# Will this change to a Trainium2 kernel pass its check?

The kernel runs 3 model parts in a row (tinystar, lstm, stablelm) on the 8 cores of one Trainium2 chip. It is written with Tile and Bass and kept as a source tree under src/, which a build step joins into one file. The check builds it, runs it in the instruction-level simulator with the race detector on, and compares the outputs with a reference. The source before the change passes.

## The change

~~~diff
--- a/src/duet.py
+++ b/src/duet.py
@@ -1,6 +1,5 @@
 from src.common import norm
 from src.common.order import Section
-from src.common.warm import warm
 from src.lstm import cell, project, start, steps
 from src.stablelm import attend, heads, load, output
 class Duet:
@@ -35,22 +34,17 @@
         heads.turned(s, self.arena, self.c, self.sl)
     def qkv(self, part):
         return lambda s: heads.project(s, self.arena, self.c, self.sl, part)
-    def warm(self, n):
-        def piece(s):
-            warm(s, self.arena, 7, self.c.ident[:], self.ls.w_back[:, 0, :], n)
-            s.done(s.pe, self.c.ident)
-        return piece
     def pieces(self):
         low, high = (0, 1), (2, 3)
         return (
-            (self.pump(2), self.second_drive, self.own_inputs(0), self.turn(2), self.warm(5)),
-            (self.pump(2), self.by_step(2), self.by_step(3), self.own_inputs(1), self.drive(1, low), self.drive(1, high), self.turn(2), self.warm(5)),
-            (self.pump(2), self.by_step(4), self.project(0), self.first_rows, self.turn(3), self.warm(5)),
-            (self.pump(2), self.by_step(5), self.own_inputs(2), self.drive(2, low), self.drive(2, high), self.statistics, self.turn(1), self.warm(5)),
-            (self.pump(2), self.turned, self.by_step(6), self.turn(3), self.warm(5)),
-            (self.pump(2), self.by_step(7), self.own_inputs(3), self.drive(3, low), self.drive(3, high), self.turn(1), self.warm(5)),
-            (self.pump(2), self.qkv(0), self.project(1), self.turn(2), self.warm(5)),
-            (self.pump(2), self.qkv(1), self.project(2), self.turn(2), self.warm(5)),
+            (self.pump(2), self.second_drive, self.own_inputs(0), self.turn(1)),
+            (self.pump(2), self.by_step(2), self.by_step(3), self.own_inputs(1), self.drive(1, low), self.drive(1, high)),
+            (self.pump(2), self.by_step(4), self.project(0), self.first_rows, self.turn(1)),
+            (self.pump(2), self.by_step(5), self.own_inputs(2), self.drive(2, low), self.drive(2, high), self.statistics),
+            (self.pump(2), self.turned, self.by_step(6)),
+            (self.pump(2), self.by_step(7), self.own_inputs(3), self.drive(3, low), self.drive(3, high)),
+            (self.pump(2), self.qkv(0), self.project(1)),
+            (self.pump(2), self.qkv(1), self.project(2)),
         )
     def sends(self):
         ls, sl, gather = self.ls, self.sl, self.exchange.gather
~~~

## Review

The diff removes the warm pieces and lowers or drops the turn pieces in Duet.pieces of src/duet.py. This look reads the file around that hunk: what do turn, pump and warm do, who consumes the pieces, and what follows them?

~~~text
$ cat -n src/duet.py | sed -n '1,80p'
1	from src.common import norm
2	from src.common.order import Section
3	from src.common.warm import warm
4	from src.lstm import cell, project, start, steps
5	from src.stablelm import attend, heads, load, output
6	class Duet:
7	    def __init__(self, lanes, arena, c, ls, sl, keys, stream, exchange):
8	        self.lanes, self.arena, self.c, self.ls, self.sl, self.stream, self.exchange = lanes, arena, c, ls, sl, stream, exchange
9	        self.keys = keys
10	        self.own = [lanes.dma(f"own{i}") for i in range(5)]
11	    def turn(self, n):
12	        return lambda s: self.keys.turn(s, n)
13	    def pump(self, n):
14	        return lambda s: self.stream.pump(s, n)
15	    def drive(self, i, quarters, step=(0, 1)):
16	        return lambda s: cell.drive(s, self.arena, self.c, self.ls, i, quarters, step)
17	    def second_drive(self, s):
18	        s.pe.wait(s.dve, s.dve.n)
19	        self.drive(0, range(4), (1,))(s)
20	    def by_step(self, n):
21	        return lambda s: s.give(("inputs", n // 2), s.dve, cell.by_step(s, s.dve, self.ls, n // 2, n % 2))
22	    def own_inputs(self, i):
23	        def piece(s):
24	            s.sp.wait(s.dve, s.dve.n)
25	            project.own_columns(s, self.c, self.ls, i, self.own[i])
26	        return piece
27	    def project(self, i):
28	        return lambda s: project.pair(s, self.arena, self.c, self.ls, i, 7)
29	    def first_rows(self, s):
30	        project.first_rows(s, self.arena, self.c, self.ls, 6)
31	    def statistics(self, s):
32	        heads.statistics(s, self.sl)
33	        load.own_input(s, self.c, self.sl, self.own[4])
34	    def turned(self, s):
35	        heads.turned(s, self.arena, self.c, self.sl)
36	    def qkv(self, part):
37	        return lambda s: heads.project(s, self.arena, self.c, self.sl, part)
38	    def warm(self, n):
39	        def piece(s):
40	            warm(s, self.arena, 7, self.c.ident[:], self.ls.w_back[:, 0, :], n)
41	            s.done(s.pe, self.c.ident)
42	        return piece
43	    def pieces(self):
44	        low, high = (0, 1), (2, 3)
45	        return (
46	            (self.pump(2), self.second_drive, self.own_inputs(0), self.turn(2), self.warm(5)),
47	            (self.pump(2), self.by_step(2), self.by_step(3), self.own_inputs(1), self.drive(1, low), self.drive(1, high), self.turn(2), self.warm(5)),
48	            (self.pump(2), self.by_step(4), self.project(0), self.first_rows, self.turn(3), self.warm(5)),
49	            (self.pump(2), self.by_step(5), self.own_inputs(2), self.drive(2, low), self.drive(2, high), self.statistics, self.turn(1), self.warm(5)),
50	            (self.pump(2), self.turned, self.by_step(6), self.turn(3), self.warm(5)),
51	            (self.pump(2), self.by_step(7), self.own_inputs(3), self.drive(3, low), self.drive(3, high), self.turn(1), self.warm(5)),
52	            (self.pump(2), self.qkv(0), self.project(1), self.turn(2), self.warm(5)),
53	            (self.pump(2), self.qkv(1), self.project(2), self.turn(2), self.warm(5)),
54	        )
55	    def sends(self):
56	        ls, sl, gather = self.ls, self.sl, self.exchange.gather
57	        inputs = lambda n: lambda: start.send_inputs(ls, self.exchange, n)
58	        rows = lambda i: lambda: self.outputs.rows(self.exchange, ls, i)
59	        tokens = lambda: self.outputs.tokens(self.exchange, ls)
60	        return ((inputs(2), inputs(3)), (inputs(4),), (lambda: gather(sl.x[:], ls.first[:]), inputs(5)), (inputs(6),), (inputs(7),),
61	                (rows(0), tokens), (rows(1),), (rows(2),))
62	    def run(self, x, outputs):
63	        self.outputs = outputs
64	        lanes, arena, c, ls, sl = self.lanes, self.arena, self.c, self.ls, self.sl
65	        start.turned(lanes, arena, c, ls, x, self.exchange)
66	        start.start_state(lanes, arena, c, ls)
67	        for n, (pieces, sends) in enumerate(zip(self.pieces(), self.sends())):
68	            steps.run(lanes, arena, c, ls, n, self.exchange, self.turn(3), pieces, sends)
69	            if n == 3:
70	                norm.power(lanes, c, sl, self.exchange.cc.last_trigger)
71	        outputs.store_tokens()
72	        with Section(lanes, "last_rows") as s:
73	            queries = heads.rotate(s, self.sl)
74	            self.qkv(2)(s)
75	            self.keys.turn(s, 2)
76	            heads.spread(s, self.arena, self.c, self.sl, queries)
77	            self.stream.pump(s, len(self.stream.loads) - self.stream.sent)
78	            self.keys.turn(s, 32 - self.keys.next)
79	            self.project(3)(s)
80	        outputs.rows(self.exchange, ls, 3)
~~~

Lines 62-80 show steps.run receives self.turn(3) and the pieces, and last_rows turns 2 and then the remainder, 32 - self.keys.next. Who else uses keys or turn or warm in src/?

~~~text
$ grep -rnE 'keys\b|\bturn\(|warm|def turn' src
src/duet.py:3:from src.common.warm import warm
src/duet.py:7:    def __init__(self, lanes, arena, c, ls, sl, keys, stream, exchange):
src/duet.py:9:        self.keys = keys
src/duet.py:11:    def turn(self, n):
src/duet.py:12:        return lambda s: self.keys.turn(s, n)
src/duet.py:34:    def turned(self, s):
src/duet.py:38:    def warm(self, n):
src/duet.py:40:            warm(s, self.arena, 7, self.c.ident[:], self.ls.w_back[:, 0, :], n)
src/duet.py:46:            (self.pump(2), self.second_drive, self.own_inputs(0), self.turn(2), self.warm(5)),
src/duet.py:47:            (self.pump(2), self.by_step(2), self.by_step(3), self.own_inputs(1), self.drive(1, low), self.drive(1, high), self.turn(2), self.warm(5)),
src/duet.py:48:            (self.pump(2), self.by_step(4), self.project(0), self.first_rows, self.turn(3), self.warm(5)),
src/duet.py:49:            (self.pump(2), self.by_step(5), self.own_inputs(2), self.drive(2, low), self.drive(2, high), self.statistics, self.turn(1), self.warm(5)),
src/duet.py:50:            (self.pump(2), self.turned, self.by_step(6), self.turn(3), self.warm(5)),
src/duet.py:51:            (self.pump(2), self.by_step(7), self.own_inputs(3), self.drive(3, low), self.drive(3, high), self.turn(1), self.warm(5)),
src/duet.py:52:            (self.pump(2), self.qkv(0), self.project(1), self.turn(2), self.warm(5)),
src/duet.py:53:            (self.pump(2), self.qkv(1), self.project(2), self.turn(2), self.warm(5)),
src/duet.py:68:            steps.run(lanes, arena, c, ls, n, self.exchange, self.turn(3), pieces, sends)
src/duet.py:75:            self.keys.turn(s, 2)
src/duet.py:78:            self.keys.turn(s, 32 - self.keys.next)
src/tinystar/layers.py:3:def run(lanes, arena, c, p, stream, exchange, ins, between, before_last, keys):
src/tinystar/layers.py:6:        project.run(lanes, arena, c, p, l, keys)
src/tinystar/layers.py:17:        ffn.run(lanes, arena, c, p, l, keys, stream, ((1, 6), (1, 12))[l])
src/tinystar/project.py:4:from src.common.warm import warm
src/tinystar/project.py:13:        n = norm.turn(s, c, 6 + h, ps, [p.xn[:, k::KT] for k in range(3 * h, 3 * h + 3)], ready)
src/tinystar/project.py:58:            cached.turn(s, 3, (s.act,))
src/tinystar/project.py:65:            cached.turn(s, 1)
src/tinystar/project.py:66:            warm(s, arena, 7, c.ident[:], p.wkv[l][:, 0:4, :], 6)
src/tinystar/ffn.py:57:            cached.turn(s, 3, (s.act,))
src/tinystar/attend.py:3:from src.common.warm import warm
src/tinystar/attend.py:13:    def keys(self):
src/tinystar/attend.py:36:        keys = p.kvall[self.l][:].rearrange("p r (j i) -> p j r i", i=16)
src/tinystar/attend.py:41:            nc.tensor.matmul(out[:, 0:tiles * P], lhsT=lhs, rhs=keys[:, b:b + tiles], start=True, stop=not last)
src/tinystar/attend.py:65:    def turn(self, g, j):
src/tinystar/attend.py:144:            warm(s, arena, 3, c.ident[:], p.qt[:, 0, :], 2)
src/tinystar/attend.py:148:                a.keys()
src/tinystar/attend.py:152:                a.turn(g, j)
src/schedule.py:12:from src.stablelm.keys import Keys
src/schedule.py:20:    halves = stablelm_load.cache(sl.keys, ins["stablelm_k_past"], 2)
src/schedule.py:21:    keys = [halves[i:i + 2] for i in range(0, len(halves), 2)]
src/schedule.py:30:    return [*first, wkv, *keys[0], w_q1, w_o1, *second[3:9], w_back, w_in, *keys[1], *keys[2], *keys[3], *second[9:], *keys[4], *start,
(64 lines in all)
~~~

The grep showed schedule.py importing Keys from src/stablelm/keys.py, and further turns in tinystar project.py and ffn.py. This look reads keys.py: what does turn wait for, which PSUM banks does it use, and who copies?

~~~text
$ cat -n src/stablelm/keys.py | sed -n '1,40p'
1	from src.common.types import P
2	from src.stablelm.config import CHUNK
3	BLOCK = 4
4	class Keys:
5	    def __init__(self, lanes, arena, c, p):
6	        self.nc, self.arena, self.c, self.p = lanes.nc, arena, c, p
7	        self.next, self.section, self.copied = 0, None, {}
8	    def turn(self, s, n, lanes=None):
9	        if self.section is not s:
10	            self.section, self.copied = s, {}
11	        nc, lanes = self.nc, lanes or (s.dve, s.act)
12	        for q in range(self.next, self.next + n):
13	            at, ps = q * BLOCK % CHUNK, self.arena.bank16(4 + q % 2)
14	            tensor = self.p.keys[q * BLOCK // CHUNK]
15	            block = tensor[:, at:at + BLOCK, :].rearrange("p b n -> p (b n)")
16	            lane = lanes[q % len(lanes)]
17	            s.arrived(s.pe, tensor)
18	            s.claim(s.pe, 4 + q % 2)
19	            if q - 2 in self.copied:
20	                s.pe.wait(*self.copied[q - 2])
21	            for i in range(8):
22	                last = nc.tensor.transpose(ps[:, i * P:(i + 1) * P], block[:, i * P:(i + 1) * P], self.c.ident[:])
23	            k = s.pe.mark(last)
24	            lane.wait(s.pe, k)
25	            self.copied[q] = (lane, lane.mark((nc.scalar.copy if lane is s.act else nc.vector.tensor_copy)(block, ps)))
26	            s.give(4 + q % 2, *self.copied[q])
27	            s.done(s.pe, tensor, self.c.ident, self.arena.pairs[2])
28	            s.done(lane, tensor, self.arena.pairs[2])
29	        self.next += n
~~~

keys.py shows turn transposing block q into bank 4 + q%2, alternating s.dve and s.act, waiting on copied[q-2] within one section, and resetting copied at a new section. Which section do steps.run, the first turn(3) and the pieces form, and in what order, in src/lstm/steps.py?

~~~text
$ cat -n src/lstm/steps.py | sed -n '1,50p'
1	from src.common.order import Section
2	from src.lstm import cell
3	def run(lanes, arena, c, p, n, exchange, wait, pieces, after):
4	    i, t = divmod(n, 2)
5	    with Section(lanes, f"step{n}") as s:
6	        if n == 0:
7	            state = p.h0t
8	            first, ready = cell.back(s, arena, p, 0, 0, state)
9	            wait(s)
10	            ready, _ = (cell.by_step(s, s.dve, p, 0, k) for k in range(2))
11	            s.pe.wait(s.dve, ready)
12	            cell.drive(s, arena, c, p, 0, range(4), (0,))
13	            first = ready = s.pe.n
14	            s.done(s.pe, state)
15	        else:
16	            state = p.state[(n - 1) // 2]
17	            first, ready = cell.back(s, arena, p, i, t, state[:, (n - 1) % 2])
18	            s.hand(s.pe, state)
19	        cell.advance(s, arena, p, i, t, ready)
20	        s.sp.wait(s.pe, first)
21	        for piece in pieces:
22	            piece(s)
23	    exchange.gather(p.state[i][:, t], p.send[t][:])
24	    for piece in after:
25	        piece()
~~~

steps.py shows one Section per step, with wait(s) run in step 0 alone; key blocks that a step no longer turns fall to later sections. Where does src/ place the arrived, claim, give, done, hand and mark methods, and where are banks claimed or given?

~~~text
$ grep -rnE 'def (arrived|claim|give|done|hand|mark|wait|take|__exit__|__enter__)|\.claim\(|\.give\(|class Section' src
src/duet.py:21:        return lambda s: s.give(("inputs", n // 2), s.dve, cell.by_step(s, s.dve, self.ls, n // 2, n % 2))
src/tinystar/project.py:37:        s.claim(s.pe, 2 + n)
src/tinystar/project.py:48:            s.give(2 + n, lane)
src/tinystar/ffn.py:24:        s.claim(s.pe, bank)
src/common/norm.py:20:    s.claim(s.pe, bank)
src/common/warm.py:2:    s.claim(s.pe, bank)
src/common/arena.py:15:    def take(self, name, shape, dtype):
src/common/stream.py:14:            s.give(t.name, s.pe)
src/common/stream.py:23:    def take(self):
src/common/stream.py:37:            s.claim(s.sp, *load.names)
src/common/order.py:4:    def mark(self, inst, by=1):
src/common/order.py:8:    def wait(self, other, n):
src/common/order.py:12:    def wait_self(self):
src/common/order.py:28:class Section:
src/common/order.py:35:    def __enter__(self):
src/common/order.py:41:    def done(self, lane, *tensors):
src/common/order.py:43:    def hand(self, lane, *tensors, skip=0):
src/common/order.py:45:    def give(self, what, lane, n=None):
src/common/order.py:47:    def claim(self, lane, *what):
src/common/order.py:51:    def arrived(self, lane, tensor):
src/common/order.py:60:    def __exit__(self, *args):
src/common/exchange.py:6:    def __enter__(self):
src/common/exchange.py:9:    def __exit__(self, *args):
src/lstm/project.py:10:    s.claim(s.pe, bank)
src/lstm/project.py:23:    s.give(bank, s.act, s.act.mark(nc.scalar.copy(p.y1[i][:].rearrange("p t u -> p (t u)"), ps)))
src/lstm/project.py:31:    s.claim(s.pe, bank)
src/lstm/project.py:34:    s.give(bank, s.dve, s.dve.mark(nc.vector.tensor_copy(p.first[:], ps)))
src/lstm/cell.py:18:    s.claim(s.pe, ("inputs", i), ("gates", i % 2))
src/lstm/cell.py:46:    s.give(("gates", i % 2), s.act, tan)
src/stablelm/attend.py:73:        s.claim(s.pe, 4 + g)
src/stablelm/attend.py:85:    def take(self, g):
src/stablelm/heads.py:20:        s.give(6 + h, lane)
src/stablelm/heads.py:26:    s.claim(s.pe, bank)
src/stablelm/heads.py:31:    s.give(p.w[n].name, s.pe, k)
src/stablelm/heads.py:34:    s.give(bank, lane, lane.mark(do(p.qkv[:, cols], ps)))
src/stablelm/heads.py:78:        s.claim(s.pe, 6 + u)
src/stablelm/heads.py:89:        s.give(6 + u, lane)
src/stablelm/heads.py:91:    s.claim(s.pe, 6)
src/stablelm/heads.py:93:    s.give(6, s.dve, regroup(s, p, arena.bank(6), p.stat[:, 7, :], p.stat[:, 0, :], 0))
src/stablelm/keys.py:18:            s.claim(s.pe, 4 + q % 2)
(41 lines in all)
~~~

The grep printed 40 of its 41 lines on claims, gives and their methods, so one is not shown; Section begins at src/common/order.py line 28. From heads.py lines 20 to 93, banks 6 and up are given without keys. This look reads order.py: how do arrived, claim, done and exit carry orders across sections?

~~~text
$ cat -n src/common/order.py | sed -n '1,80p'
1	class Lane:
2	    def __init__(self, engine, sem):
3	        self.engine, self.sem, self.n, self.seen = engine, sem, 0, {}
4	    def mark(self, inst, by=1):
5	        inst.then_inc(self.sem, by)
6	        self.n += by
7	        return self.n
8	    def wait(self, other, n):
9	        if n > self.seen.get(other, 0):
10	            self.engine.wait_ge(other.sem, n)
11	            self.seen[other] = n
12	    def wait_self(self):
13	        self.wait(self, self.n)
14	class Lanes:
15	    def __init__(self, tc):
16	        nc = tc.nc
17	        self.tc, self.nc = tc, nc
18	        self.pe = Lane(nc.tensor, tc.alloc_semaphore("lane_pe"))
19	        self.act = Lane(nc.scalar, tc.alloc_semaphore("lane_act"))
20	        self.dve = Lane(nc.vector, tc.alloc_semaphore("lane_dve"))
21	        self.pool = Lane(nc.gpsimd, tc.alloc_semaphore("lane_pool"))
22	        self.sp = Lane(nc.sync, None)
23	        self.dmas = []
24	    def dma(self, name):
25	        lane = Lane(None, self.tc.alloc_semaphore(name))
26	        self.dmas.append(lane)
27	        return lane
28	class Section:
29	    def __init__(self, lanes, name):
30	        self.lanes, self.name, self.keys, self.credits, self.arrivals = lanes, name, {}, {}, {}
31	        self.ends, self.hands = {}, []
32	        self.pe, self.act, self.dve, self.pool, self.sp = lanes.pe, lanes.act, lanes.dve, lanes.pool, lanes.sp
33	    def _all(self):
34	        return [self.pe, self.act, self.dve, self.pool, self.sp, *self.lanes.dmas]
35	    def __enter__(self):
36	        for lane in self._all():
37	            lane.n, lane.seen = 0, {}
38	        self.guard = self.lanes.tc.tile_critical(name=self.name, done=self.keys)
39	        self.guard.__enter__()
40	        return self
41	    def done(self, lane, *tensors):
42	        self.ends.setdefault(lane, {}).update((t.name, t) for t in tensors)
43	    def hand(self, lane, *tensors, skip=0):
44	        self.hands.append((lane, lane.n + skip, tensors))
45	    def give(self, what, lane, n=None):
46	        self.credits.setdefault(what, []).append((lane, lane.n if n is None else n))
47	    def claim(self, lane, *what):
48	        for one in what:
49	            for other, n in self.credits.pop(one, ()):
50	                lane.wait(other, n)
51	    def arrived(self, lane, tensor):
52	        for dma, n in self.arrivals.get(tensor.name, ()):
53	            lane.wait(dma, n)
54	    def load(self, lane, out, in_, *tensors, engine=None, run=None):
55	        cap = {"max_dma_last_dim": run} if run else {}
56	        n = lane.mark((engine or self.lanes.nc.sync).dma_start(out=out, in_=in_, **cap), 16)
57	        if tensors:
58	            self.done(lane, *tensors)
59	        return n
60	    def __exit__(self, *args):
61	        if args[0] is None:
62	            for lane, n, tensors in self.hands:
63	                self.keys.setdefault((lane.sem, min(n, lane.n)), []).extend(t[:] for t in tensors)
64	            for lane in self._all():
65	                if lane.n:
66	                    self.keys.setdefault((lane.sem, lane.n), []).extend(t[:] for t in self.ends.get(lane, {}).values())
67	        return self.guard.__exit__(*args)
~~~

order.py shows done keys released at the lane's final count, credits and counts kept per section. Open hazards: unmarked PE work formerly covered by the marks of the removed turns and warm, banks 4 to 7, stream overwrites, and hand counts. This look reads src/lstm/cell.py: are its waits, banks and done lists self-sufficient?

~~~text
$ cat -n src/lstm/cell.py | sed -n '1,80p'
1	from src.common.types import P, Act, Alu
2	from src.lstm.config import CELL, FORGET, FT, IN, KT, OUT, PER, PITCH, SEQS
3	def gates_of(arena, i):
4	    return arena.bank(2 * (i % 2), 2)
5	def fold(s, p):
6	    both = p.w_in[:, 0:2, :]
7	    s.dve.mark(s.lanes.nc.vector.tensor_tensor(both, both, p.w_in[:, FT:KT, :], Alu.add))
8	    s.done(s.dve, p.w_in)
9	def by_step(s, lane, p, i, t):
10	    src = p.xt[2 * i + t]
11	    view = src[:].rearrange("p r (f b) -> p f b r", f=FT)
12	    do = {s.dve: s.lanes.nc.vector.tensor_copy, s.act: s.lanes.nc.scalar.copy, s.pool: s.lanes.nc.gpsimd.tensor_copy}[lane]
13	    n = lane.mark(do(p.xs[i][:, t].rearrange("p f (b r) -> p f b r", r=8), view))
14	    s.done(lane, p.xs[i], src)
15	    return n
16	def drive(s, arena, c, p, i, quarters, steps=(0, 1)):
17	    nc, gates = s.lanes.nc, gates_of(arena, i)
18	    s.claim(s.pe, ("inputs", i), ("gates", i % 2))
19	    for q in quarters:
20	        out = gates[:, q * PITCH + steps[0] * SEQS:q * PITCH + (steps[-1] + 1) * SEQS]
21	        for k in range(FT):
22	            nc.tensor.matmul(out, lhsT=p.w_in[:, k, q * P:(q + 1) * P], rhs=p.xs[i][:, steps[0]:steps[-1] + 1, k, :], start=i > 0 and q % 2 == 0 and k == 0, stop=False,
23	                             skip_group_check=True)
24	        last = nc.tensor.matmul(out, lhsT=p.b_in[:, q * P:(q + 1) * P], rhs=c.ones[:, 0:len(steps) * SEQS], start=False, stop=False,
25	                                skip_group_check=True)
26	    s.pe.mark(last)
27	    s.done(s.pe, p.w_in, p.b_in, p.xs[i], c.ones, arena.pairs[i % 2])
28	def back(s, arena, p, i, t, state):
29	    nc, gates = s.lanes.nc, gates_of(arena, i)
30	    for q in (IN, FORGET, OUT, CELL):
31	        at = q * PITCH + t * SEQS
32	        for k in range(KT):
33	            last = nc.tensor.matmul(gates[:, at:at + SEQS], lhsT=p.w_back[:, k, q * P:(q + 1) * P], rhs=state[:, k, :], start=i + t == 0 and q % 2 == 0 and k == 0,
34	                                    stop=k == KT - 1, skip_group_check=True)
35	            if q == IN and k == 0:
36	                first = s.pe.mark(last)
37	    s.done(s.pe, p.w_back, arena.pairs[i % 2])
38	    return first, s.pe.mark(last)
39	def advance(s, arena, p, i, t, ready):
40	    nc, gates = s.lanes.nc, gates_of(arena, i)
41	    view = gates.rearrange("p (q n) -> p q n", n=PITCH)[:, :, t * SEQS:(t + 1) * SEQS]
42	    old, new = p.cell[t], p.cell[1 - t]
43	    s.act.wait(s.pe, ready)
44	    sig = s.act.mark(nc.scalar.activation(p.gate[:, 0:3, :], view[:, 0:3, :], Act.Sigmoid))
45	    tan = s.act.mark(nc.scalar.activation(p.gate[:, CELL, :], view[:, CELL, :], Act.Tanh))
46	    s.give(("gates", i % 2), s.act, tan)
47	    s.hand(s.act, arena.pairs[i % 2])
48	    s.dve.wait(s.act, sig)
49	    s.dve.mark(nc.vector.tensor_tensor(p.prod[:, 1, :], p.gate[:, FORGET, :], old[:], Alu.mult))
50	    s.dve.wait(s.act, tan)
51	    s.dve.mark(nc.vector.tensor_tensor(p.prod[:, 0, :], p.gate[:, IN, :], p.gate[:, CELL, :], Alu.mult))
52	    s.dve.wait_self()
53	    n = s.dve.mark(nc.vector.tensor_tensor(new[:], p.prod[:, 0, :], p.prod[:, 1, :], Alu.add))
54	    s.act.wait(s.dve, n)
55	    n = s.act.mark(nc.scalar.activation(p.prod[:, 0, :], new[:], Act.Tanh))
56	    s.dve.wait(s.act, n)
57	    s.hand(s.act, p.gate, p.prod, new)
58	    s.dve.mark(nc.vector.tensor_tensor(p.send[t][:], p.gate[:, OUT, :], p.prod[:, 0, :], Alu.mult))
59	    s.hand(s.dve, p.send[t])
60	    s.hand(s.dve, p.gate, p.prod, *p.cell, skip=1)
~~~

cell.py shows drive and back marking their last matmul, gates in banks 0 to 3, and a hand with skip=1 that order.py line 63 clips to lane.n. Those hazards look closed there. This look reads heads.py: do statistics, turned, project, rotate and spread mark their work, and does any touch banks 4 or 5?

~~~text
$ cat -n src/stablelm/heads.py | sed -n '1,80p'
1	from src.common import norm
2	from src.common.types import P, Act, Alu, Axis
3	from src.stablelm.config import BATCH, E, EPS, GROUPS, HALF, HEADS, KT, OWN, PER, ROT
4	def halves(p):
5	    x = p.x[:].rearrange("b r n -> b (r n)")
6	    return [x[:, h * 512:(h + 1) * 512] for h in range(2)]
7	def statistics(s, p):
8	    norm.stats(s, halves(p), p, EPS)
9	    s.done(s.dve, p.x)
10	def turned(s, arena, c, p):
11	    ready = [norm.centre(s, p.xn[:, h * 512:(h + 1) * 512], x, p) for h, x in enumerate(halves(p))]
12	    s.done(s.dve, p.mv, p.rstd, p.xn, p.x)
13	    for h, lane in enumerate((s.dve, s.act)):
14	        ps = arena.bank16(6 + h)
15	        n = norm.turn(s, c, 6 + h, ps, [p.xn[:, k * P:(k + 1) * P] for k in range(4 * h, 4 * h + 4)], ready[h])
16	        lane.wait(s.pe, n)
17	        for k in (*range(4 * h, 4 * h + 4), *range(8 + 4 * h, 12 + 4 * h)):
18	            i = k % 4
19	            norm.scale(s, lane, p.ht[:, k, :], ps[:, i * P:(i + 1) * P], p.vec[:, k:k + 1], p.vec[:, KT + k:KT + k + 1])
20	        s.give(6 + h, lane)
21	        s.done(lane, p.ht, p.vec, arena.pairs[3])
22	    s.done(s.pe, p.xn, c.ident, arena.pairs[3])
23	def project(s, arena, c, p, n):
24	    nc = s.lanes.nc
25	    bank, cols = 6 + n % 2, slice(n * OWN, (n + 1) * OWN)
26	    s.claim(s.pe, bank)
27	    ps = arena.bank(bank)[:, 0:OWN]
28	    for k in range(KT):
29	        nc.tensor.matmul(ps, lhsT=p.ht[:, k, :], rhs=p.w[n][:, k, :], start=k == 0, stop=False)
30	    k = s.pe.mark(nc.tensor.matmul(ps, lhsT=c.ones[:, 0:P], rhs=p.bias[:, cols], start=False, stop=True))
31	    s.give(p.w[n].name, s.pe, k)
32	    lane, do = (s.dve, nc.vector.tensor_copy) if n % 2 else (s.act, nc.scalar.copy)
33	    lane.wait(s.pe, k)
34	    s.give(bank, lane, lane.mark(do(p.qkv[:, cols], ps)))
35	    s.done(s.pe, p.ht, p.w[n], p.bias, c.ones, arena.pairs[3])
36	    s.done(lane, p.qkv, arena.pairs[3])
37	def rotate(s, p):
38	    nc = s.lanes.nc
39	    x = p.qkv[:, 0:2 * OWN].rearrange("p (h t r) -> p h t r", h=2 * HEADS, r=ROT)[:, :, 0:2, :]
40	    a, b = (p.rot[:, i, :].rearrange("p (h t r) -> p h t r", t=2, r=ROT) for i in range(2))
41	    s.dve.mark(nc.vector.tensor_tensor(a, x, p.cs[:, 0:2, :].unsqueeze(1).to_broadcast([P, 2 * HEADS, 2, ROT]), Alu.mult))
42	    for t in range(2):
43	        one = p.cs[:, 2 + t:3 + t, :].to_broadcast([P, 2 * HEADS, ROT])
44	        s.dve.mark(nc.vector.tensor_tensor(b[:, :, t, :], x[:, :, 1 - t, :], one, Alu.mult))
45	    s.dve.wait_self()
46	    n = s.dve.mark(nc.vector.tensor_tensor(x, a, b, Alu.add))
47	    s.dve.wait_self()
48	    q, k = p.qkv[:, 0:OWN], p.qkv[:, OWN:2 * OWN]
49	    s.dve.mark(nc.vector.tensor_tensor(k, q, k, Alu.mult))
50	    s.dve.wait_self()
51	    s.dve.mark(nc.vector.tensor_reduce(p.stat[:, 7, :], k.rearrange("p (h e) -> p h e", e=E), axis=Axis.X, op=Alu.add))
52	    s.act.wait(s.dve, n)
53	    for t in range(2):
54	        n = s.act.mark(nc.scalar.copy(p.qd[:, :, t * E:(t + 1) * E], q.rearrange("p (h e) -> p h e", e=E)))
55	    s.done(s.dve, p.qkv, p.rot, p.cs)
56	    s.done(s.act, p.qkv, p.qd)
57	    return n
58	def regroup(s, p, ps, values, out, picks, rows=slice(0, P)):
59	    nc, n = s.lanes.nc, rows.stop - rows.start
60	    spread = p.conv[:, picks, 0:n].rearrange("p (c j) -> p c j", j=PER)
61	    cols = n // PER
62	    first = rows.start // PER
63	    wide = values[:, first:first + cols].unsqueeze(2).to_broadcast([P, cols, PER])
64	    k = s.dve.mark(nc.vector.tensor_tensor(spread, wide, p.place[:].unsqueeze(1).to_broadcast([P, cols, PER]), Alu.mult))
65	    s.pe.wait(s.dve, k)
66	    k = s.pe.mark(nc.tensor.matmul(ps[rows, 0:GROUPS], lhsT=p.conv[:, picks, 0:n], rhs=p.quarter[:], start=True, stop=True))
67	    s.dve.wait(s.pe, k)
68	    k = s.dve.mark(nc.vector.tensor_copy(out[rows], ps[rows, 0:GROUPS]))
69	    s.done(s.pe, p.conv, p.quarter)
70	    s.done(s.dve, p.conv, p.place, p.stat)
71	    return k
72	def spread(s, arena, c, p, ready):
73	    nc = s.lanes.nc
74	    n = s.dve.mark(nc.vector.memset(p.qx[:], 0.0))
75	    s.pe.wait(s.act, ready)
76	    for u, (lane, do) in enumerate(((s.dve, nc.vector.tensor_copy), (s.act, nc.scalar.copy))):
77	        ps = arena.bank16(6 + u)
78	        s.claim(s.pe, 6 + u)
79	        for i in range(2):
80	            last = nc.tensor.transpose(ps[:, i * P:(i + 1) * P], p.qd[:, 2 * u + i, :], c.ident[:])
~~~

heads.py shows project marking its final matmul, giving its bank, and using banks 6 and 7, and turned and spread using 6 and 7; lines up to 80 never take 4 or 5. Delayed turns now fall mostly into last_rows with stream.pump. This look reads stream.py: what does pump claim, and how do arrivals reach turn?

~~~text
$ cat -n src/common/stream.py | sed -n '1,60p'
1	RING = 10
2	class Load:
3	    def __init__(self, tensor, *copies, run=None):
4	        self.tensor, self.copies, self.names, self.run = tensor, copies, [tensor.name], run
5	    def over(self, *tensors):
6	        self.names += [t.name for t in tensors]
7	        return self
8	class Slots:
9	    def __init__(self, tensors):
10	        self.tensors, self.put, self.got = tensors, 0, 0
11	    def free(self, s, *tensors):
12	        s.hand(s.pe, *tensors)
13	        for t in tensors:
14	            s.give(t.name, s.pe)
15	    def load(self, view):
16	        self.put += 1
17	        t = self.tensors[(self.put - 1) % len(self.tensors)]
18	        return Load(t, (t[:], view))
19	    def halves(self, low, high):
20	        load = self.load(low)
21	        half = load.tensor.shape[0] // 2
22	        return Load(load.tensor, (load.tensor[0:half], low), (load.tensor[half:], high))
23	    def take(self):
24	        self.got += 1
25	        return self.tensors[(self.got - 1) % len(self.tensors)]
26	class Stream:
27	    def __init__(self, lanes):
28	        self.lanes = lanes
29	        self.rings = [lanes.dma(f"ring{i}") for i in range(RING)]
30	        self.loads, self.sent = [], 0
31	    def add(self, loads):
32	        self.loads += loads
33	    def pump(self, s, n=1):
34	        for load in self.loads[self.sent:self.sent + n]:
35	            lane = self.rings[self.sent % RING]
36	            s.sp.wait(lane, lane.n)
37	            s.claim(s.sp, *load.names)
38	            for out, in_ in load.copies:
39	                s.load(lane, out, in_, run=load.run)
40	            s.hand(lane, load.tensor)
41	            s.arrivals.setdefault(load.tensor.name, []).append((lane, lane.n))
42	            self.sent += 1
~~~

stream.py shows each load waiting in SP order for its ring and for credits of overlaid names, and publishing arrivals turn waits on. Still open: who else lies on banks 4 and 5, and which sections follow last_rows. Which lines in src/ use pairs, banks, sections or over?

~~~text
$ grep -rnE '\.over\(|Section\(|pairs\[2\]|arena\.bank|p\.keys|sl\.keys|self\.keys =|keys\.turn|skip=' src
src/duet.py:9:        self.keys = keys
src/duet.py:12:        return lambda s: self.keys.turn(s, n)
src/duet.py:72:        with Section(lanes, "last_rows") as s:
src/duet.py:75:            self.keys.turn(s, 2)
src/duet.py:78:            self.keys.turn(s, 32 - self.keys.next)
src/duet.py:82:        with Section(lanes, "decode") as s:
src/tinystar/start.py:21:    ps = arena.bank16(6)[:, 0:2 * P]
src/tinystar/start.py:33:    gap = arena.region("act", skip=36 * 1024).take("gap", [P, 2 * P], F32)
src/tinystar/start.py:37:    with Section(lanes, "start") as s:
src/tinystar/start.py:48:        s.done(s.pe, arena.pairs[2], c.ident)
src/tinystar/start.py:49:        s.done(s.dve, arena.pairs[2])
src/tinystar/start.py:52:    with Section(lanes, "masks") as s:
src/tinystar/start.py:57:    with Section(lanes, "vectors") as s:
src/tinystar/start.py:59:        s.done(s.pe, arena.pairs[2], c.ident)
src/tinystar/start.py:60:        s.done(s.dve, arena.pairs[2])
src/tinystar/project.py:12:        ps = arena.bank16(6 + h)
src/tinystar/project.py:26:    out = arena.bank(0)[:, 0:P]
src/tinystar/project.py:36:        out = arena.bank(2 + n)[:, 0:P]
src/tinystar/project.py:56:    with Section(lanes, f"project{l}") as s:
src/tinystar/plan.py:10:        act = arena.region("act", skip=12 * 1024)
src/tinystar/plan.py:31:        const = arena.region("const", skip=2048)
src/tinystar/plan.py:33:        late = arena.region("act", skip=43904)
src/tinystar/ffn.py:10:        cols, out = slice(h * HALF, (h + 1) * HALF), arena.bank(2 + h)[:, 0:HALF]
src/tinystar/ffn.py:32:                last = nc.tensor.matmul(arena.bank(bank)[:, i * P:(i + 1) * P], lhsT=w[:, k, :], rhs=p.ht[:, k, :], start=k == 0, stop=k == KT - 1)
src/tinystar/ffn.py:40:            n = s.act.mark(nc.scalar.activation(p.hid[:, t, :], arena.bank(bank)[:, i * P:(i + 1) * P], Act.Gelu_apprx_tanh,
src/tinystar/ffn.py:46:    with Section(lanes, f"out{l}") as s:
src/tinystar/ffn.py:55:    with Section(lanes, f"ffn{l}") as s:
src/tinystar/ffn.py:62:        s.done(s.pe, p.ht, p.xn, pairs[0], pairs[2], pairs[3])
src/tinystar/ffn.py:63:        s.done(s.act, p.ht, p.hid, p.vec[l], pairs[0], pairs[2], pairs[3])
src/tinystar/attend.py:25:        ps = self.arena.bank16(7)
src/tinystar/attend.py:40:            out = self.arena.bank(b // 4 if m > 1 else 2)
src/tinystar/attend.py:46:        ps = self.arena.bank(0, 2) if m > 1 else self.arena.bank(2)
src/tinystar/attend.py:53:        return self.arena.bank(4 + n % 2)
src/tinystar/attend.py:82:        self.weighed[g, j] = s.act.mark(self.nc.scalar.activation(p.pt[n % 4][:, 0:cols], self.arena.bank(bank)[:, 0:cols], Act.Exp))
src/tinystar/attend.py:94:        out = self.arena.bank(6 + g % 2)[0:E, first * P:]
src/tinystar/attend.py:97:            last = nc.tensor.matmul(self.arena.bank(3)[:, m:m + 1], lhsT=weights[:, (m - first) * P:(m - first + 1) * P], rhs=p.ones[:, 0:1],
src/tinystar/attend.py:103:        self.inverted[g] = s.dve.mark(nc.vector.reciprocal(p.inv[:], self.arena.bank(3)[:, 0:4]))
src/tinystar/attend.py:112:        ps = self.arena.bank(6 + g % 2)
src/tinystar/attend.py:137:    with Section(lanes, f"attend{l}") as s:
src/tinystar/load.py:27:    ps = arena.bank16(bank)[:, 0:n]
(103 lines in all)
~~~

The grep listed tinystar lines on banks 4 and 5 and a decode section after last_rows, cut at 40 of 103 lines, so the complete bank list is not shown. Open: project and first_rows banks and marks. This look reads src/lstm/project.py: is its bank use ordered without warm behind it?

~~~text
$ cat -n src/lstm/project.py | sed -n '1,50p'
1	import concourse.bass as bass
2	from src.common.types import P, Alu
3	from src.lstm.config import FT, KT, SEQS
4	def own_columns(s, c, p, i, lane):
5	    src = p.xs[i][:, :, bass.ds(c.pid % FT, 1), :].rearrange("p t f b -> p t (f b)")
6	    s.load(lane, p.xown[:, 2 * i:2 * i + 2, :], src, p.xown, p.xs[i])
7	def pair(s, arena, c, p, i, bank):
8	    nc = s.lanes.nc
9	    ps = arena.bank(bank)[:, 0:2 * SEQS]
10	    s.claim(s.pe, bank)
11	    for k in range(KT):
12	        last = nc.tensor.matmul(ps, lhsT=p.w_own[:, k, :], rhs=p.state[i][:, :, k, :], start=k == 0, stop=k == KT - 1)
13	    n = s.pe.mark(last)
14	    s.dve.wait(s.pe, n)
15	    n = s.dve.mark(nc.vector.scalar_tensor_tensor(p.yt[:].rearrange("p t b -> p (t b)"), ps, p.b_own[:, 0:1],
16	                                                  p.xown[:, 2 * i:2 * i + 2, :].rearrange("p t b -> p (t b)"), Alu.add, Alu.add))
17	    s.pe.wait(s.dve, n)
18	    ps = arena.bank16(bank)[0:SEQS, 0:2 * P]
19	    for t in range(2):
20	        last = nc.tensor.transpose(ps[:, t * P:(t + 1) * P], p.yt[:, t, :], c.ident[:])
21	    n = s.pe.mark(last)
22	    s.act.wait(s.pe, n)
23	    s.give(bank, s.act, s.act.mark(nc.scalar.copy(p.y1[i][:].rearrange("p t u -> p (t u)"), ps)))
24	    s.done(s.pe, p.w_own, p.state[i], p.yt, c.ident, arena.pairs[bank // 2])
25	    s.done(s.dve, p.yt, p.b_own, p.xown, arena.pairs[bank // 2])
26	    s.hand(s.act, p.y1[i])
27	    s.done(s.act, arena.pairs[bank // 2])
28	def first_rows(s, arena, c, p, bank):
29	    nc = s.lanes.nc
30	    ps = arena.bank16(bank)[:, 0:P]
31	    s.claim(s.pe, bank)
32	    n = s.pe.mark(nc.tensor.transpose(ps, p.yt[:].rearrange("p t b -> p (t b)")[:, 0:P], c.ident[:]))
33	    s.dve.wait(s.pe, n)
34	    s.give(bank, s.dve, s.dve.mark(nc.vector.tensor_copy(p.first[:], ps)))
35	    s.done(s.pe, p.yt)
36	    s.hand(s.dve, p.first)
~~~

project.py shows pair and first_rows marking, claiming and giving banks 7 and 6 without warm; pair also releases pairs[3]. In step 3 statistics, formerly followed by turn(1) and warm, is now the last piece. This look reads src/common/norm.py: do stats, centre, turn, scale and power mark and release their work without a later mark?

~~~text
$ cat -n src/common/norm.py | sed -n '1,60p'
1	from contextlib import nullcontext
2	from src.common.types import P, Act, Alu
3	def stats(s, chunks, p, eps):
4	    for i, x in enumerate(chunks):
5	        s.dve.mark(s.lanes.nc.vector.bn_stats(p.st[:, i, :], x))
6	    finish_stats(s, p, eps)
7	def finish_stats(s, p, eps):
8	    nc = s.lanes.nc
9	    s.dve.wait_self()
10	    s.dve.mark(nc.vector.bn_aggr(p.mv[:], p.st[:]))
11	    s.dve.wait_self()
12	    s.dve.mark(nc.vector.tensor_scalar(p.rstd[:], p.mv[:, 1:2], eps, None, Alu.add))
13	    s.done(s.dve, p.st, p.mv, p.rstd)
14	def power(lanes, c, p, send=None):
15	    with lanes.tc.issue_after(send.ins) if send is not None else nullcontext():
16	        lanes.nc.gpsimd.tensor_tensor(p.rstd[:], p.rstd[:], c.minus_half[:], Alu.pow)
17	def centre(s, out, x, p):
18	    return s.dve.mark(s.lanes.nc.vector.tensor_scalar(out, x, p.mv[:, 0:1], p.rstd[:, 0:1], Alu.subtract, Alu.mult))
19	def turn(s, c, bank, ps, tiles, ready):
20	    s.claim(s.pe, bank)
21	    s.pe.wait(s.dve, ready)
22	    for n, t in enumerate(tiles):
23	        last = s.lanes.nc.tensor.transpose(ps[:, n * P:(n + 1) * P], t, c.ident[:])
24	    return s.pe.mark(last)
25	def scale(s, lane, out, ps, gain, bias):
26	    nc = s.lanes.nc
27	    if lane is s.dve:
28	        return lane.mark(nc.vector.tensor_scalar(out, ps, gain, bias, Alu.mult, Alu.add))
29	    return lane.mark(nc.scalar.activation(out, ps, Act.Identity, bias=bias, scale=gain))
~~~

norm.py answers the last question: stats, centre and scale mark their operations, turn marks its last transpose, and finish_stats releases st, mv and rstd at line 13; power marks nothing and, given a send, is traced under tc.issue_after. The full list of users of banks 4 and 5 and the decode section stayed unread. Does the check confirm that moving turns to last_rows and removing warm leaves outputs intact?

## Verdict

1. Change: pieces turn 2 key blocks instead of 16, and the warm pieces go. duet.py line 78 turns 32 - self.keys.next, so the blocks left out move into last_rows, before decode at line 82.
2. Keys: keys.py lines 17 to 26 wait on arrivals, bank credits and copied[q-2], reset per section. Pump at duet.py line 77 precedes the remainder, and stream.py line 41 publishes arrivals. Block numbering still fixes bank and lane.
3. Banks 6 and 7: heads.py lines 26 and 34 and lstm/project.py lines 10, 23, 31 and 34 claim and give without warm. Gates use banks 0 to 3 (cell.py line 4). The lines read of heads.py and lstm/project.py do not take 4 or 5; the complete list was not seen, so this is open with small weight.
4. Release counts, the weightiest risk: hand with skip=1 (cell.py line 60) may now lack a later DVE mark in step 0. order.py line 63 clips to lane.n, still after line 58's multiply. How Tile treats merged keys was not read; likely harmless.
5. Unmarked tails: cell.py lines 26 and 38, heads.py line 30, lstm/project.py lines 13, 21 and 32, and norm.py lines 5 to 13 mark their own work, so no later mark is needed.
6. Blocking: pe.wait in turn targets earlier copies, and SP waits on earlier credits, so no cycle shows. Likely passes.

Forecast: passes.

## The check

~~~text
tile_stack_tinystar_lstm_stablelm.py: 34 modules, 1536 lines
Relative error of output 0 in the simulator: 4.693e-03
Relative error of output 1 in the simulator: 4.977e-03
Relative error of output 2 in the simulator: 6.113e-03
1 passed
~~~

## What the pass rests on

The check passed with relative errors from 4.693e-03 to 6.113e-03, so the moved turns leave outputs intact. The pieces now turn 2 blocks instead of 16, so 14 fall to the remainder at src/duet.py line 78. Does the kernel fail when the remainder no longer takes those 14, and in which way?

The remainder 32 - self.keys.next at src/duet.py line 78 of the old source guards the completeness of the key transposes: it grows by the 14 blocks that the pieces gave up. With 14 subtracted, last_rows turns as many blocks there as before the change, and the last 14 blocks stay in the orientation in which they were loaded. Decode then likely takes attention scores from unturned keys. The bytes are written through the same tensors, so a failed comparison with the reference is likely, with no race, deadlock or bad read.

~~~diff
--- a/src/duet.py
+++ b/src/duet.py
@@ -69,7 +69,7 @@
             self.keys.turn(s, 2)
             heads.spread(s, self.arena, self.c, self.sl, queries)
             self.stream.pump(s, len(self.stream.loads) - self.stream.sent)
-            self.keys.turn(s, 32 - self.keys.next)
+            self.keys.turn(s, 32 - self.keys.next - 14)
             self.project(3)(s)
         outputs.rows(self.exchange, ls, 3)
         outputs.store_rows()
~~~

The kernel should build and run to its end, and the comparison should fail with wrong values: one output, likely StableLM's, should show a relative error far above 6.113e-03, while the other two should keep their errors.

~~~text
tile_stack_tinystar_lstm_stablelm.py: 34 modules, 1536 lines
Relative error of output 0 in the simulator: 4.693e-03
Relative error of output 1 in the simulator: 4.977e-03
Relative error of output 2 in the simulator: 2.517e-01
E   AssertionError: relative error 2.516782e-01 > 2e-2 in output 2
E   assert 0.2516782334630495 < 0.02
1 failed
~~~

## Why

The change keeps the total of key blocks turned. Keys.turn in src/stablelm/keys.py counts blocks in self.next, which a new section does not reset. In src/duet.py the pieces now turn 2 blocks instead of 16, so 32 - self.keys.next (line 78 before the change) grows by 14, and last_rows turns the rest before the decode section. With 14 subtracted there, the comparison failed: the error of output 2 went from 6.113e-03 to 2.517e-01, while outputs 0 and 1 kept theirs. That run bears out the count; the runs do not isolate the bank waits, the arrival waits or the removal of warm. In these runs the comparison held when the remainder took every block left over, and failed in output 2 when it left 14 unturned.

Read before the verdict: src/duet.py:1-80, src/stablelm/keys.py:1-40, src/lstm/steps.py:1-50, src/common/order.py:1-80, src/lstm/cell.py:1-80, src/stablelm/heads.py:1-80, src/common/stream.py:1-60, src/lstm/project.py:1-50, src/common/norm.py:1-60.
